# Will this change to a Trainium2 kernel pass its check?

The kernel runs 3 model parts in a row (siglip, confl, internlm) on the 8 cores of one Trainium2 chip. It is written with Tile and Bass and kept as a source tree under src/, which a build step joins into one file. The check builds it, runs it in the instruction-level simulator with the race detector on, and compares the outputs with a reference. The source before the change passes.

## The change

~~~diff
--- a/src/common/attention.py
+++ b/src/common/attention.py
@@ -4,20 +4,21 @@
 ACT = mybir.ActivationFunctionType
 AX = mybir.AxisListType
 COMBOS = 8
-PV = ((2, 3), (4, 7))
+SCORES = (0, 1, 3)
+PV = ((2, 2), (4, 7))
 def score(nc, a, s, n, i, q, k):
-    if n + i > 1:
-        nc.tensor.wait_ge(s.at_e, n + i - 1)
-    nc.tensor.matmul(a.f32(i % 2), q(i % 2, i // 2), k(i % 2), start=True, stop=True).then_inc(s.at_s, 1)
+    if n + i > 2:
+        nc.tensor.wait_ge(s.at_e, n + i - 2)
+    nc.tensor.matmul(a.f32(SCORES[i % 3]), q(i % 2, i // 2), k(i % 2), start=True, stop=True).then_inc(s.at_s, 1)
 def peak(nc, a, s, n, i):
     nc.vector.wait_ge(s.at_s, n + i + 1)
-    nc.vector.tensor_reduce(a["sm"][:, i % 4, 0:1], a.f32(i % 2), AX.X, ALU.max, negate=True).then_inc(s.at_m, 1)
+    nc.vector.tensor_reduce(a["sm"][:, i % 4, 0:1], a.f32(SCORES[i % 3]), AX.X, ALU.max, negate=True).then_inc(s.at_m, 1)
 def power(nc, a, s, n, i):
     sm = a["sm"][:, i % 4, :]
     nc.scalar.wait_ge(s.at_m, n + i + 1)
     if n + i > 2:
         nc.scalar.wait_ge(s.at_t, n + i - 2)
-    nc.scalar.activation(a["P"][:, i % 3, :], a.f32(i % 2), ACT.Exp, bias=sm[:, 0:1], accum_out=sm[:, 1:2]).then_inc(s.at_e, 1)
+    nc.scalar.activation(a["P"][:, i % 3, :], a.f32(SCORES[i % 3]), ACT.Exp, bias=sm[:, 0:1], accum_out=sm[:, 1:2]).then_inc(s.at_e, 1)
 def scale(nc, a, s, n, i):
     sm = a["sm"][:, i % 4, :]
     nc.vector.wait_ge(s.at_e, n + i + 1)
@@ -40,8 +41,8 @@
         nc.scalar.wait_ge(s.at_v, n + i - 1)
     nc.scalar.copy(a["PT"][:, i % 2, :], a.f32(5 + i % 2)).then_inc(s.at_c, 1)
 def region(a, i, dh, rows):
-    lo = rows * (i % 2)
-    return a.bank[PV[i // 4][i % 2]][lo : lo + dh, 0:256]
+    lo, col = rows * (i % 2), 0 if rows or i // 4 else 256 * (i % 2)
+    return a.bank[PV[i // 4][i % 2]][lo : lo + dh, col : col + 256]
 def weigh(nc, a, s, n, i, v, dh, rows):
     nc.tensor.wait_ge(s.at_c, n + i + 1)
     c0 = (i // 2 % 2) * 128
@@ -56,19 +57,21 @@
     score(nc, a, s, n, 0, q, k)
     peak(nc, a, s, n, 0)
     power(nc, a, s, n, 0)
-    score(nc, a, s, n, 1, q, k)
-    peak(nc, a, s, n, 1)
+    for i in (1, 2):
+        score(nc, a, s, n, i, q, k)
+        peak(nc, a, s, n, i)
     warm(nc, a, idle, PV[0][0])
     for i in range(COMBOS + 2):
         if i + 1 < COMBOS:
             power(nc, a, s, n, i + 1)
         if i < COMBOS:
             scale(nc, a, s, n, i)
-        if i in (5, 6):
-            out(nc, a, s, n, i - 3, mix, bias, dh, rows)
-        if i + 2 < COMBOS:
-            score(nc, a, s, n, i + 2, q, k)
-            peak(nc, a, s, n, i + 2)
+        if i == 6:
+            for j in (2, 3):
+                out(nc, a, s, n, j, mix, bias, dh, rows)
+        if i + 3 < COMBOS:
+            score(nc, a, s, n, i + 3, q, k)
+            peak(nc, a, s, n, i + 3)
         if 0 < i <= COMBOS:
             keep(nc, a, s, n, i - 1)
         if i > 1:
--- a/src/confl/attn.py
+++ b/src/confl/attn.py
@@ -3,6 +3,7 @@
 from src.confl.config import D, DH, W
 def run(nc, a, s, stream, n, outs, pieces, k0):
     nc.tensor.wait_ge(s.rot_dve, 7)
+    nc.tensor.wait_ge(s.rot_act, 4)
     rows = lambda hd: slice(64 * hd, 64 * hd + 64)
     q = lambda hd, t: a["qT"][:, hd, t * 128 : t * 128 + 128]
     k = lambda hd: a["kT"][:, 0, :]
@@ -10,8 +11,8 @@
     mix = lambda hd, h: a["mixT"][rows(hd), 0, h * 256 : h * 256 + 256]
     out = lambda h: project(nc, a, s, stream, h, outs, tuple(x + 2 * h * y for x, y in zip(pieces, (2, 1, 1))))
     half0 = out(0)
-    rest = lambda: (nc.tensor.wait_ge(s.rot_dve, 8), nc.tensor.wait_ge(s.rot_act, 4))
-    attention.run(nc, a, s, n, q, k, v, mix, lambda hd: 0.0, DH, 64, 5, {1: [rest], 8: half0[0:2], 9: half0[2:4]})
+    rest = lambda: nc.tensor.wait_ge(s.rot_dve, 8)
+    attention.run(nc, a, s, n, q, k, v, mix, lambda hd: 0.0, DH, 64, 5, {0: [rest], 8: half0[0:2], 9: half0[2:4]})
     own.seed(nc, a, s, 0, k0, W)
     mlp.down(out(1), {})
     own.seed(nc, a, s, 1, k0, W)
~~~

## Review

The change touches the attention pipeline in src/common/attention.py, its score banks, its semaphore thresholds and its output regions. What does the file look like before the change?

~~~text
$ cat -n src/common/attention.py | sed -n '1,80p'
1	from concourse import mybir
2	from src.common.warm import warm
3	ALU = mybir.AluOpType
4	ACT = mybir.ActivationFunctionType
5	AX = mybir.AxisListType
6	COMBOS = 8
7	PV = ((2, 3), (4, 7))
8	def score(nc, a, s, n, i, q, k):
9	    if n + i > 1:
10	        nc.tensor.wait_ge(s.at_e, n + i - 1)
11	    nc.tensor.matmul(a.f32(i % 2), q(i % 2, i // 2), k(i % 2), start=True, stop=True).then_inc(s.at_s, 1)
12	def peak(nc, a, s, n, i):
13	    nc.vector.wait_ge(s.at_s, n + i + 1)
14	    nc.vector.tensor_reduce(a["sm"][:, i % 4, 0:1], a.f32(i % 2), AX.X, ALU.max, negate=True).then_inc(s.at_m, 1)
15	def power(nc, a, s, n, i):
16	    sm = a["sm"][:, i % 4, :]
17	    nc.scalar.wait_ge(s.at_m, n + i + 1)
18	    if n + i > 2:
19	        nc.scalar.wait_ge(s.at_t, n + i - 2)
20	    nc.scalar.activation(a["P"][:, i % 3, :], a.f32(i % 2), ACT.Exp, bias=sm[:, 0:1], accum_out=sm[:, 1:2]).then_inc(s.at_e, 1)
21	def scale(nc, a, s, n, i):
22	    sm = a["sm"][:, i % 4, :]
23	    nc.vector.wait_ge(s.at_e, n + i + 1)
24	    nc.vector.reciprocal(sm[:, 2:3], sm[:, 1:2]).then_inc(s.at_r, 1)
25	    nc.gpsimd.wait_ge(s.at_r, n + i + 1)
26	    if n + i > 2:
27	        nc.gpsimd.wait_ge(s.at_t, n + i - 2)
28	    nc.gpsimd.tensor_scalar(a["inverse"][:, i % 3, :], a["ident"][:, :], sm[:, 2:3], None, ALU.mult).then_inc(s.at_p, 1)
29	def turn(nc, a, s, n, i):
30	    t, P, ps = nc.tensor, a["P"][:, i % 3, :], a.f32(5 + i % 2)
31	    t.wait_ge(s.at_p, n + i + 1)
32	    if n + i > 1:
33	        t.wait_ge(s.at_c, n + i - 1)
34	    for c in range(4):
35	        x = t.matmul(ps[:, c * 128 : c * 128 + 128], P[:, c * 128 : c * 128 + 128], a["inverse"][:, i % 3, :], start=True, stop=True, skip_group_check=True)
36	    x.then_inc(s.at_t, 1)
37	def keep(nc, a, s, n, i):
38	    nc.scalar.wait_ge(s.at_t, n + i + 1)
39	    if n + i > 1:
40	        nc.scalar.wait_ge(s.at_v, n + i - 1)
41	    nc.scalar.copy(a["PT"][:, i % 2, :], a.f32(5 + i % 2)).then_inc(s.at_c, 1)
42	def region(a, i, dh, rows):
43	    lo = rows * (i % 2)
44	    return a.bank[PV[i // 4][i % 2]][lo : lo + dh, 0:256]
45	def weigh(nc, a, s, n, i, v, dh, rows):
46	    nc.tensor.wait_ge(s.at_c, n + i + 1)
47	    c0 = (i // 2 % 2) * 128
48	    po = region(a, i, dh, rows)[:, c0 : c0 + 128]
49	    for c in range(4):
50	        x = nc.tensor.matmul(po, v(c, i % 2), a["PT"][:, i % 2, c * 128 : c * 128 + 128], start=c == 0, stop=c == 3, skip_group_check=True)
51	    x.then_inc(s.at_v, 1)
52	def out(nc, a, s, n, i, mix, bias, dh, rows):
53	    nc.vector.wait_ge(s.at_v, n + i + 1)
54	    nc.vector.tensor_scalar(mix(i % 2, i // 4), region(a, i, dh, rows), bias(i % 2), None, ALU.add).then_inc(s.at_x, 1)
55	def run(nc, a, s, n, q, k, v, mix, bias, dh, rows, idle, between):
56	    score(nc, a, s, n, 0, q, k)
57	    peak(nc, a, s, n, 0)
58	    power(nc, a, s, n, 0)
59	    score(nc, a, s, n, 1, q, k)
60	    peak(nc, a, s, n, 1)
61	    warm(nc, a, idle, PV[0][0])
62	    for i in range(COMBOS + 2):
63	        if i + 1 < COMBOS:
64	            power(nc, a, s, n, i + 1)
65	        if i < COMBOS:
66	            scale(nc, a, s, n, i)
67	        if i in (5, 6):
68	            out(nc, a, s, n, i - 3, mix, bias, dh, rows)
69	        if i + 2 < COMBOS:
70	            score(nc, a, s, n, i + 2, q, k)
71	            peak(nc, a, s, n, i + 2)
72	        if 0 < i <= COMBOS:
73	            keep(nc, a, s, n, i - 1)
74	        if i > 1:
75	            weigh(nc, a, s, n, i - 2, v, dh, rows)
76	            if i > COMBOS - 1:
77	                out(nc, a, s, n, i - 2, mix, bias, dh, rows)
78	        if i < COMBOS:
79	            turn(nc, a, s, n, i)
80	        for step in between.get(i, ()):
~~~

The file shows scores at banks 0 and 1 and PV at banks 2, 3, 4, 7. Open hazards: bank 3 shared with another tensor, out(2) reading bank 2 during weigh(3), at_e thresholds across runs, the moved rot waits. The file left open who else touches the attention banks and semaphores. Which lines in src set, wait on or clear the at_ and rot_ semaphores, or call attention.run?

~~~text
$ grep -rnE 'at_[a-z]\b|rot_|attention\.' src
src/common/attention.py:10:        nc.tensor.wait_ge(s.at_e, n + i - 1)
src/common/attention.py:11:    nc.tensor.matmul(a.f32(i % 2), q(i % 2, i // 2), k(i % 2), start=True, stop=True).then_inc(s.at_s, 1)
src/common/attention.py:13:    nc.vector.wait_ge(s.at_s, n + i + 1)
src/common/attention.py:14:    nc.vector.tensor_reduce(a["sm"][:, i % 4, 0:1], a.f32(i % 2), AX.X, ALU.max, negate=True).then_inc(s.at_m, 1)
src/common/attention.py:17:    nc.scalar.wait_ge(s.at_m, n + i + 1)
src/common/attention.py:19:        nc.scalar.wait_ge(s.at_t, n + i - 2)
src/common/attention.py:20:    nc.scalar.activation(a["P"][:, i % 3, :], a.f32(i % 2), ACT.Exp, bias=sm[:, 0:1], accum_out=sm[:, 1:2]).then_inc(s.at_e, 1)
src/common/attention.py:23:    nc.vector.wait_ge(s.at_e, n + i + 1)
src/common/attention.py:24:    nc.vector.reciprocal(sm[:, 2:3], sm[:, 1:2]).then_inc(s.at_r, 1)
src/common/attention.py:25:    nc.gpsimd.wait_ge(s.at_r, n + i + 1)
src/common/attention.py:27:        nc.gpsimd.wait_ge(s.at_t, n + i - 2)
src/common/attention.py:28:    nc.gpsimd.tensor_scalar(a["inverse"][:, i % 3, :], a["ident"][:, :], sm[:, 2:3], None, ALU.mult).then_inc(s.at_p, 1)
src/common/attention.py:31:    t.wait_ge(s.at_p, n + i + 1)
src/common/attention.py:33:        t.wait_ge(s.at_c, n + i - 1)
src/common/attention.py:36:    x.then_inc(s.at_t, 1)
src/common/attention.py:38:    nc.scalar.wait_ge(s.at_t, n + i + 1)
src/common/attention.py:40:        nc.scalar.wait_ge(s.at_v, n + i - 1)
src/common/attention.py:41:    nc.scalar.copy(a["PT"][:, i % 2, :], a.f32(5 + i % 2)).then_inc(s.at_c, 1)
src/common/attention.py:46:    nc.tensor.wait_ge(s.at_c, n + i + 1)
src/common/attention.py:51:    x.then_inc(s.at_v, 1)
src/common/attention.py:53:    nc.vector.wait_ge(s.at_v, n + i + 1)
src/common/attention.py:54:    nc.vector.tensor_scalar(mix(i % 2, i // 4), region(a, i, dh, rows), bias(i % 2), None, ALU.add).then_inc(s.at_x, 1)
src/common/sems.py:1:LOCAL = """zero up_pe up_act dn_pe dn_act dn_dve at_s at_m at_e at_r at_p at_t
src/common/sems.py:2:at_c at_v at_x con_pool con_dve col_act fin fin1 fin2 fin3 res_in
src/common/sems.py:4:v_act v_dve res_pe res_act vec_in cst_dve vec_pe vec_dve rot_pe rot_dve
src/common/sems.py:5:rot_act tab_pe tab_dve norm_in row_in glu_pe glu_act glu_dve cv_pe cv_dve cv_tr
src/confl/attn.py:5:    nc.tensor.wait_ge(s.rot_dve, 7)
src/confl/attn.py:13:    rest = lambda: (nc.tensor.wait_ge(s.rot_dve, 8), nc.tensor.wait_ge(s.rot_act, 4))
src/confl/attn.py:14:    attention.run(nc, a, s, n, q, k, v, mix, lambda hd: 0.0, DH, 64, 5, {1: [rest], 8: half0[0:2], 9: half0[2:4]})
src/confl/attn.py:21:    return mlp.steps(nc, a, s, h, pieces, D, lhs, [128], a["cw_o"], [(s.at_x, outs + 2 * h + 2)], stream.at(plan.WO), (1, 3))
src/confl/qkv.py:15:        t.wait_ge(s.rot_dve, 2)
src/confl/qkv.py:23:            h and t.wait_ge(s.rot_act, 1)
src/confl/qkv.py:26:        x.then_inc(s.rot_pe, 1)
src/confl/qkv.py:29:            v.wait_ge(s.rot_pe, 6 * h + i + 1)
src/confl/qkv.py:31:            v.tensor_scalar(raw[:, cols], a.f32(ACC[i], 256), vec("b_k" if i else "b_q"), 1.0 if i else SCALE, ALU.add, ALU.mult).then_inc(s.rot_dve, 1)
src/confl/qkv.py:33:            nc.scalar.wait_ge(s.rot_pe, 6 * h + 3)
src/confl/qkv.py:34:            nc.scalar.activation(a["vraw"][:, h, :], a.f32(ACC[2], 256), ACT.Identity, bias=vec("b_v")).then_inc(s.rot_act, 1)
src/confl/qkv.py:38:        t.wait_ge(s.rot_dve, 4 * h + i + 1)
src/confl/qkv.py:39:        t.matmul(a.f32(SWAP[i], 256), a["swap"][:, :], (a["qraw"], a["kraw"])[i][:, cols], start=True, stop=True).then_inc(s.rot_pe, 1)
src/confl/qkv.py:40:    t.wait_ge(s.rot_act, 2 * h + 1)
(49 lines in all)
~~~

attention.run is called at confl/attn.py line 14; the list stopped at 40 lines, so other callers are still open. rot_act is raised at confl/qkv.py line 34, and ACC and SWAP banks appear there. Which banks are they, and how do the PE, Vector and Scalar steps of confl/qkv.py order their reads?

~~~text
$ cat -n src/confl/qkv.py | sed -n '1,70p'
1	from concourse import mybir
2	from src.common import exchange, tokens
3	from src.confl import plan
4	from src.confl.config import K, SCALE
5	ALU = mybir.AluOpType
6	ACT = mybir.ActivationFunctionType
7	ACC, SWAP, VT = (0, 1, 4), (7, 2), 3
8	ORDER = ((0, 1), (1, 0))
9	def project(nc, a, s, stream, h, arrived, copies, vec, hooks={}):
10	    t, v, hall, w = nc.tensor, nc.vector, a[f"hall{h}"], a["cw_qkv"]
11	    cols = slice(h * 256, h * 256 + 256)
12	    for i in range(3):
13	        t.wait_ge(*stream.at(plan.WQ + i))
14	    if h:
15	        t.wait_ge(s.rot_dve, 2)
16	    def acc(i):
17	        return lambda c, start, stop: t.matmul(a.f32(ACC[i], 256), w[:, i, c, :], tokens.half(hall, c), start=start, stop=stop)
18	    both = exchange.chunks(nc, s, h, K, arrived, (acc(0), acc(1)))
19	    for i in range(3):
20	        if i < 2:
21	            x = next(both)
22	        else:
23	            h and t.wait_ge(s.rot_act, 1)
24	            for c in range(K):
25	                x = acc(i)(c, c == 0, c == K - 1)
26	        x.then_inc(s.rot_pe, 1)
27	        hooks.get(i, lambda: None)()
28	        if i < 2:
29	            v.wait_ge(s.rot_pe, 6 * h + i + 1)
30	            raw = a["qraw"] if i == 0 else a["kraw"]
31	            v.tensor_scalar(raw[:, cols], a.f32(ACC[i], 256), vec("b_k" if i else "b_q"), 1.0 if i else SCALE, ALU.add, ALU.mult).then_inc(s.rot_dve, 1)
32	        else:
33	            nc.scalar.wait_ge(s.rot_pe, 6 * h + 3)
34	            nc.scalar.activation(a["vraw"][:, h, :], a.f32(ACC[2], 256), ACT.Identity, bias=vec("b_v")).then_inc(s.rot_act, 1)
35	    t.wait_ge(s.dn_act, copies[0])
36	    t.wait_ge(s.dn_dve, copies[1])
37	    for i in ORDER[h]:
38	        t.wait_ge(s.rot_dve, 4 * h + i + 1)
39	        t.matmul(a.f32(SWAP[i], 256), a["swap"][:, :], (a["qraw"], a["kraw"])[i][:, cols], start=True, stop=True).then_inc(s.rot_pe, 1)
40	    t.wait_ge(s.rot_act, 2 * h + 1)
41	    for u in range(2):
42	        x = t.transpose(a.b16(VT, 256)[:, u * 128 : u * 128 + 128], a["vraw"][:, h, u * 128 : u * 128 + 128], a["ident"][:, :])
43	    x.then_inc(s.rot_pe, 1)
44	def clear(nc, a, s):
45	    nc.vector.wait_ge(s.at_s, 8)
46	    nc.vector.memset(a["qT"][64:128, 0, :], 0.0)
47	    nc.vector.memset(a["qT"][0:64, 1, :], 0.0)
48	def rotate(nc, a, s, h):
49	    v, cols = nc.vector, slice(h * 256, h * 256 + 256)
50	    for n, i in enumerate(ORDER[h]):
51	        raw, dst = ((a["qraw"], a["qT"]), (a["kraw"], a["kT"]))[i]
52	        t1 = a["rt"][:, i, :]
53	        v.wait_ge(s.rot_pe, 6 * h + 4 + n)
54	        v.tensor_tensor(t1, a.f32(SWAP[i], 256), a["sinT"][:, cols], ALU.mult)
55	        v.tensor_tensor(raw[:, cols], raw[:, cols], a["cosT"][:, cols], ALU.mult)
56	        v.drain()
57	        if i:
58	            v.tensor_tensor(dst[:, 0, cols], raw[:, cols], t1, ALU.add).then_inc(s.rot_dve, 1)
59	        else:
60	            v.tensor_tensor(dst[0:64, 0, cols], raw[0:64, cols], t1[0:64, :], ALU.add)
61	            v.tensor_tensor(dst[64:128, 1, cols], raw[64:128, cols], t1[64:128, :], ALU.add).then_inc(s.rot_dve, 1)
62	    nc.scalar.wait_ge(s.rot_pe, 6 * h + 6)
63	    nc.scalar.copy(a["V"][:, 2 * h : 2 * h + 2, 0:128], a.b16(VT, 256).rearrange("p (u e) -> p u e", u=2)).then_inc(s.rot_act, 1)
~~~

In confl/qkv.py bank 3 is VT, filled at line 42 and read at line 63, where rot_act is raised; SWAP[1] is bank 2, read at line 54. Which modules call attention, confl attn, rotate or own.seed, and which lines are they?

~~~text
$ grep -rnE 'attention|attn|rotate\(|own\.|qkv\.clear|import .*qkv|qkv\.' src
src/prologue.py:5:from src.siglip import entry, qkv
src/prologue.py:28:    qkv.clear(nc, a, s)
src/schedule.py:8:from src.confl import attn, chain, conv, ff, tables
src/schedule.py:10:from src.confl import qkv as cqkv
src/schedule.py:12:from src.internlm import qkv as iqkv
src/schedule.py:13:from src.siglip import attn as sattn
src/schedule.py:26:    out = lambda h, k: own.launch(nc, a, s, h, k, 256)
src/schedule.py:27:    keep = lambda h, k: own.save(nc, a, s, h, k, 256)
src/schedule.py:33:    sattn.run(nc, a, s, stream)
src/schedule.py:37:    own.launch(nc, a, s, 0, 0, 288)
src/schedule.py:42:    own.launch(nc, a, s, 1, 0, 288)
src/schedule.py:50:    cqkv.clear(nc, a, s)
src/schedule.py:66:    own.launch(nc, a, s, 0, 2, 256, False)
src/schedule.py:68:    own.seed(nc, a, s, 1, 2, 256)
src/schedule.py:71:    cqkv.project(nc, a, s, stream, 0, 3, (24, 8), C1, {0: lambda: got(1, 2, 0.5, True), 1: lambda: go(1, 2, 1)})
src/schedule.py:73:    cqkv.rotate(nc, a, s, 0)
src/schedule.py:75:    cqkv.project(nc, a, s, stream, 1, 3, (24, 8), C1)
src/schedule.py:77:    cqkv.rotate(nc, a, s, 1)
src/schedule.py:81:    attn.run(nc, a, s, stream, 8, 4, (32, 24, 8), 3)
src/schedule.py:84:    own.launch(nc, a, s, 0, 3, 256, False)
src/schedule.py:101:    iqkv.angles(nc, a)
src/schedule.py:108:        own.seed(nc, a, s, h, 4, 256)
src/schedule.py:123:        iqkv.fold(nc, a, s, stream, C(f"ilm_g{t}"), t)
src/schedule.py:126:    own.seed(nc, a, s, 1, 5, 256)
src/schedule.py:129:        own.average(nc, a, s, 1, 5)
src/schedule.py:146:    iqkv.project(nc, a, s, 6)
src/schedule.py:147:    iqkv.rotate(nc, a, s)
src/schedule.py:148:    scores.cached(nc, a, s, lambda: (own.seed(nc, a, s, 0, 5, 256), own.total(nc, a, s, 0, 5, 256)))
src/schedule.py:149:    scores.softmax(nc, a, s, lambda: own.add(nc, a, s, 0, 5, 256, 0.5))
src/schedule.py:150:    own.rows(nc, a, s, 0, own.place(a, 0, 5, 256))
src/schedule.py:156:    own.average(nc, a, s, 0, 5)
src/internlm/qkv.py:42:def rotate(nc, a, s):
src/confl/chain.py:5:    seeded or own.seed(nc, a, s, h, k, W)
src/confl/chain.py:6:    own.total(nc, a, s, h, k, W)
src/confl/chain.py:7:    own.update(nc, a, s, h, k, W, factor)
src/confl/chain.py:9:    v, t, x, y, ps = nc.vector, nc.tensor, a["xown"][:, h, :], a[f"y0_{h}"], a.f32(own.BANK + h, Ws)
src/confl/chain.py:10:    own.seed(nc, a, s, h, k, Ws)
src/confl/chain.py:11:    own.total(nc, a, s, h, k, Ws)
src/confl/chain.py:14:    v.tensor_tensor(y[:, :], ps, x[:, 0:Ws], own.ALU.add).then_inc(s.y_dve, 1)
src/confl/chain.py:22:    own.rows(nc, a, s, h, x[:, 0:W])
(69 lines in all)
~~~

The listing shows sattn.run at schedule.py line 33, cqkv.rotate at lines 73 and 77, and attn.run with n 8 at line 81; it stopped at 40 lines of 69. The first attention is still unread. What are the preloads and the waits of siglip/attn.py?

~~~text
$ cat -n src/siglip/attn.py | sed -n '1,30p'
1	from src.common import attention, exchange, mlp
2	from src.siglip import chain, plan
3	from src.siglip.config import D, DH
4	def run(nc, a, s, stream):
5	    q = lambda hd, t: a["qT"][:, hd, t * 128 : t * 128 + 128]
6	    k = lambda hd: a["kT"][:, hd, :]
7	    v = lambda c, hd: a["V"][:, c, hd * DH : hd * DH + DH]
8	    mix = lambda hd, h: a["mixT"][0:DH, hd, h * 256 : h * 256 + 256]
9	    for sem in (s.qk_dve, s.qk_act, s.v_act, s.v_dve):
10	        nc.tensor.wait_ge(sem, 2)
11	    for load in (plan.BO, plan.BD):
12	        nc.tensor.wait_ge(*stream.at(load))
13	    nc.vector.wait_ge(s.norm_in, 128)
14	    nc.gpsimd.wait_ge(s.v_pe, 4)
15	    exchange.credit(nc, s, s.free, *(a[n][:] for n in ("recv0", "recv1", "hall0", "hall1")))
16	    half0 = project(nc, a, s, stream, 0)
17	    half0.insert(0, lambda: nc.gpsimd.wait_ge(s.free, exchange.ARRIVE))
18	    attention.run(nc, a, s, 0, q, k, v, mix, lambda hd: a["qkvb"][0:DH, 4 + hd : 5 + hd], DH, 0, 5, {8: half0[0:4], 9: half0[4:7]})
19	    mlp.down(project(nc, a, s, stream, 1), {})
20	    chain.collect(nc, a, s, 0)
21	def project(nc, a, s, stream, h):
22	    lhs = lambda m, u: a["mixT"][:, m, h * 256 + u * 128 : h * 256 + u * 128 + 128]
23	    ready = [(s.at_x, 2 * h + 1), (s.at_x, 2 * h + 2)]
24	    return mlp.steps(nc, a, s, h, (6 * h, 2 * h, 4 * h), D, lhs, [128, 128], a["sw_o"], ready, stream.at(plan.WO), (1, 2, 4, 5))
~~~

siglip/attn.py awaits v_act and v_dve at lines 9 and 10, and prologue.py line 5 imports siglip/qkv. Which bank numbers does siglip/qkv.py use, and does one of them equal 3, the bank that score(2) writes before the loop?

~~~text
$ cat -n src/siglip/qkv.py | sed -n '1,80p'
1	from concourse import mybir
2	from src.siglip import plan
3	from src.siglip.config import DH, HEADS, K, QKV, SCALE
4	ALU = mybir.AluOpType
5	ACT = mybir.ActivationFunctionType
6	BANKS = (4, 7, 5, 6)
7	def clear(nc, a, s):
8	    nc.gpsimd.wait_ge(s.vec_pe, 2)
9	    for n in ("sw_o", "qT", "kT", "mixT"):
10	        x = nc.gpsimd.memset(a[n][64:128, :, :], 0.0)
11	    x.then_inc(s.zero, 1)
12	FOLD = (6, 6, 2)
13	def fold(nc, a, s, stream, part):
14	    t, w, ps, bias = nc.tensor, a["sw_qkv"], a.f32(FOLD[part], 6), a["biasA"]
15	    t.wait_ge(s.col_act, 1)
16	    t.wait_ge(*stream.at(plan.WQ + part))
17	    if part == 2:
18	        t.wait_ge(s.n1_evd, 3)
19	    for hd in range(HEADS):
20	        out = ps[0:DH, 2 * part + hd : 2 * part + hd + 1]
21	        for c in range(K):
22	            x = t.matmul(out, w[:, part, c, hd * DH : hd * DH + DH], bias[:, c : c + 1], start=c == 0, stop=c == K - 1, skip_group_check=True)
23	    part and x.then_inc(s.fold_pe, 1)
24	def scale(nc, a, s, stream, i):
25	    nc.vector.wait_ge(s.col_act, 1)
26	    nc.vector.wait_ge(*stream.at(plan.WQ + i))
27	    gain = a["gainA"][:, :].unsqueeze(2).broadcast_to([128, K, QKV])
28	    nc.vector.tensor_tensor(a["sg_qkv"][:, i, :, :], a["sw_qkv"][:, i, :, :], gain, ALU.mult).then_inc(s.fold_w, 1)
29	def scale_k(nc, a, s, stream):
30	    nc.scalar.wait_ge(s.col_act, 1)
31	    nc.scalar.wait_ge(*stream.at(plan.WK))
32	    for c in range(K):
33	        x = nc.scalar.activation(a["sg_qkv"][:, 1, c, :], a["sw_qkv"][:, 1, c, :], ACT.Copy, scale=a["gainA"][:, c : c + 1])
34	    x.then_inc(s.fold_k, 1)
35	def biases(nc, a, s, cols, v):
36	    part = slice(4, 6) if v else slice(0, 4)
37	    nc.vector.wait_ge(s.fold_pe, 1 + v)
38	    nc.vector.tensor_tensor(a["qkvb"][0:DH, part], a.f32(FOLD[2 * v], 6)[0:DH, part], cols[0:DH, part], ALU.add).then_inc(s.fold_dve, 1)
39	def keys(nc, a, s, h):
40	    t, h1, w = nc.tensor, a["h1"], a["sg_qkv"]
41	    t.wait_ge(s.n1_act, 2 * h + 2)
42	    t.wait_ge(s.n1_evd, 2 * h + 2)
43	    for g in range(4):
44	        i, hd = g // 2, g % 2
45	        t.wait_ge(*((s.fold_w, 1), (s.fold_k, 1))[i])
46	        if g == 3 and h == 0:
47	            t.wait_ge(s.fold_dve, 1)
48	        ps = a.f32(BANKS[g])[0:DH, h * 256 : h * 256 + 256]
49	        for c in range(K):
50	            x = t.matmul(ps, w[:, i, c, hd * DH : hd * DH + DH], h1[:, c, h * 256 : h * 256 + 256], start=c == 0, stop=c == K - 1, skip_group_check=True)
51	        x.then_inc(s.qk_pe, 1)
52	def keep(nc, a, s):
53	    nc.vector.wait_ge(s.fold_dve, 1)
54	    for eng in (nc.vector, nc.scalar, nc.tensor):
55	        eng.wait_ge(s.zero, 1)
56	    for g in range(4):
57	        i, hd = g // 2, g % 2
58	        ps, b = a.f32(BANKS[g])[0:DH, :], a["qkvb"][0:DH, g : g + 1]
59	        if i:
60	            nc.scalar.wait_ge(s.fold_dve, 1)
61	            nc.scalar.wait_ge(s.qk_pe, 5 + g)
62	            nc.scalar.activation(a["kT"][0:DH, hd, :], ps, ACT.Identity, bias=b).then_inc(s.qk_act, 1)
63	        else:
64	            nc.vector.wait_ge(s.qk_pe, 5 + g)
65	            nc.vector.tensor_scalar(a["qT"][0:DH, hd, :], ps, b, SCALE, ALU.add, ALU.mult).then_inc(s.qk_dve, 1)
66	def values(nc, a, s):
67	    t, h1, w = nc.tensor, a["h1"], a["sg_qkv"]
68	    t.wait_ge(s.fold_w, 2)
69	    t.wait_ge(s.fold_dve, 2)
70	    for u in range(4):
71	        ps = a.f32((u + 2) % 4, QKV)
72	        if u == 2:
73	            t.wait_ge(s.res_act, 2)
74	        for c in range(K):
75	            x = t.matmul(ps, h1[:, c, u * 128 : u * 128 + 128], w[:, 2, c, :], start=c == 0, stop=c == K - 1)
76	        x.then_inc(s.v_pe, 1)
77	        eng, sem = ((nc.scalar, s.v_act), (nc.vector, s.v_dve))[u % 2]
78	        eng.wait_ge(s.v_pe, u + 1)
79	        (eng.tensor_copy if u % 2 else eng.copy)(a["V"][:, u, 0:QKV], ps).then_inc(sem, 1)
~~~

siglip/qkv.py values() uses banks 2, 3, 0 and 1, whose reads raise v_act and v_dve, both awaited at attn.py lines 9 and 10, so bank 3 is free for score(2) there. Bank 2 is still in doubt: out(2) may read it while weigh(3) writes it. What does the library source hold on PSUM bank access, pending zero regions and race checks?

~~~text
$ grep -rnE '[Rr]ace.?[Dd]etect|psum.*(bank|zero)|zero.?region|skip_group_check|bank.*(collision|conflict|hazard)|pending_zero' lib/concourse
(library or docs, not printed)
~~~

The lib hits pointed to race_detector.pyi lines 2, 75, 112 and 241. What does race_detector.pyi say about ordering on one engine and about PSUM granularity?

~~~text
$ cat -n lib/concourse/race_detector.pyi | sed -n '1,80p'
(library or docs, not printed)
~~~

race_detector.pyi lines 44 to 49 describe a bank conflict class for two engines in one bank and one 32-partition quadrant with no order, bytes aside. Which lines of the docs folder speak of race conditions, drain on one engine, or concurrent PSUM bank access?

~~~text
$ grep -rnE 'race (condition|detector)|\bdrain\b|PSUM bank.*(same|both|concurrent|simultan|fatal)|(same|one) (PSUM )?bank' docs
(library or docs, not printed)
~~~

How do the docs state the exact conditions of that bank conflict class?

~~~text
$ grep -rnE 'PSUM_COLLISION|PsumBankConflict|bank collision|quadrant' docs/trainium-docs/memories/02-psum.md
(library or docs, not printed)
~~~

The same class needs partitions of both accesses. siglip/attn.py uses DH with rows 0 and confl/attn.py uses DH with rows 64. What values have DH and D in both config files?

~~~text
$ grep -rnE '\b(DH|D|QKV|K|HEADS|W)\b.*=' src
src/internlm/config.py:2:K = 8
src/internlm/plan.py:3:W = (40, 41, 43, 44, 45, 46)
src/internlm/plan.py:25:            stream.load(nc.sync, W[2 * i + t], out, w[1024 * t : 1024 * t + 1024, :].rearrange("(p c) n -> p c n", c=8))
src/common/mlp.py:29:def steps(nc, a, s, h, n, D, lhs, sizes, w, ready, loaded, dve=(), later=None):
src/common/vectors.py:29:    W = out.shape[1]
src/common/vectors.py:31:        row = ap[g * W : g * W + W].rearrange("(r w) -> r w", r=1)
src/common/own.py:21:        t.matmul(ps, a["ident32"][:, :], a["xown"][:, h, 0:W], start=True, stop=False, skip_group_check=True)
src/common/own.py:22:    t.matmul(ps, ones(a, h, k)[1][:, :], a["brow"][:, BIAS[k], 0:W], start=not direct, stop=False, skip_group_check=True)
src/common/own.py:28:            i = t.matmul(ps[32 * g : 32 * g + 32, :], sel[:, u, :], recv[:, u, g * W : g * W + W], start=False, stop=u == 1, skip_group_check=True)
src/common/own.py:37:def update(nc, a, s, h, k, W, factor=1.0):
src/common/own.py:58:    v, xn, tmp, K = nc.vector, a[f"xn{h}"][:, 0:W], a[f"tmp{h}"][:, 0:W], W // 32
src/common/own.py:64:    v.transpose(a[f"hsend{h}"][:, 0:W].rearrange("p (c t) -> p c t", c=K), xn.rearrange("p (q c) -> p c q", c=K)).then_inc(s.own_dve[h], 1)
src/common/own.py:68:def launch(nc, a, s, h, k, W, hold=True):
src/confl/config.py:1:D, K, W = 1024, 8, 256
src/confl/config.py:2:DH, HEADS = 64, 2
src/siglip/config.py:1:D, K, W = 1152, 9, 288
src/siglip/config.py:2:DH, HEADS, QKV = 72, 2, 144
src/siglip/plan.py:32:    put(WO, a["sw_o"][0:DH, :, :], g("w_o").rearrange("(h p) n -> p h n", p=DH))
src/siglip/qkv.py:22:            x = t.matmul(out, w[:, part, c, hd * DH : hd * DH + DH], bias[:, c : c + 1], start=c == 0, stop=c == K - 1, skip_group_check=True)
src/siglip/qkv.py:50:            x = t.matmul(ps, w[:, i, c, hd * DH : hd * DH + DH], h1[:, c, h * 256 : h * 256 + 256], start=c == 0, stop=c == K - 1, skip_group_check=True)
src/siglip/qkv.py:62:            nc.scalar.activation(a["kT"][0:DH, hd, :], ps, ACT.Identity, bias=b).then_inc(s.qk_act, 1)
src/siglip/entry.py:49:            i = nc.tensor.matmul(ps[32 * g : 32 * g + 32, :], a["ident"][r, r], a["x64"][r, W * g : W * g + W], start=True, stop=True, skip_group_check=True)
~~~

The grep pointed to memories/02-psum.md lines 183 to 206, and siglip/config.py line 2 gives DH 72, so heads 0 and 1 of the first attention share quadrants. What do those lines demand of two engines in one bank, and do reads count?

~~~text
$ cat -n docs/trainium-docs/memories/02-psum.md | sed -n '183,208p'
(library or docs, not printed)
~~~

The page says unordered accesses of two engines to one bank and quadrant raise the conflict whatever their bytes. Bank 3 is closed in both attentions, and in the first attention out(2) has no order against weigh(3) in bank 2. How does the changed kernel fare in the check?

## Verdict

1. The change adds bank 3 as a third score slot, puts heads 0 and 1 of half 0 in bank 2, and moves out(2) from i=5 to i=6, where out(3) already stood.
2. Bank 3: siglip/attn.py lines 9-10 await v_act and v_dve, raised after the values() reads. In confl, the new rot_act 4 wait covers the VT copy (confl/qkv.py line 63). Closed.
3. Score reuse: score(i) awaits at_e n+i-2, the Exp of i-3. Across runs, turn(7) awaits at_p, reached through at_r and at_e. Closed.
4. The rot_dve 8 wait stands before score(4), the first reader of qT's second half. Closed.
5. Bank 2, confl: rows=64, DH=64, so the heads keep to different quadrants. Closed.
6. Bank 2, siglip: rows=0, DH=72, so both heads use partitions 0-71, at different columns. Before, weigh(3) wrote bank 3. Now out(2) awaits only at_v 3, while weigh(3) raises at_v 4. Ahead of out(2), scale(6) awaits at_e 7; power(6) awaits at_t 4, and turn(3) precedes weigh(3). Score(7), behind peak(7), precedes it too. Nothing orders the pair; 02-psum.md line 206 makes that a PsumBankConflict whatever the bytes.
7. Whether a wait passes on more than its target stays open. Point 6 weighs most: data race.

Forecast: data race.

## The check

~~~text
tile_stack_siglip_confl_internlm.py: 41 modules, 1532 lines
E   concourse.bass_interp.WorkerRaceCondition: Worker process crashed during simulation: 1 (exit code 1), 2 (exit code 1), 3 (exit code 1), 4 (exit code 1), 5 (exit code 1), 6 (exit code 1), 7 (exit code 1), 8 (exit code 1)
E   Worker 1 raised bass_rust.PsumBankConflict: PSUM bank conflict (core 0): DVE READ(bank2) and the earlier PE WRITE(bank2) both use PSUM bank 2, partitions 0-31, and nothing orders them: the earlier instruction is PE instruction #285 and engine DVE is only synchronized with PE instructions through #277. Two engines may not access one 2048-byte PSUM bank within the same 32-partition quadrant at the same time, reads included and whether or not their bytes overlap (here partitions 0-71 on PE and 0-71 on DVE): the bank is one single-ported RAM per partition and the hardware does not arbitrate. On trn2 the NEFF runs to completion and NRT reports TRAINIUM_NC_ERROR_TYPE_PSUM_COLLISION (NRT_EXEC_COMPLETED_WITH_ERR, code 1004), a colliding read can return corrupted data and a colliding Activation or DVE write is mostly dropped; measured for every pairing of a PE write, an Activation read or write and a DVE read or write in one block, clean across quadrants and across banks. Order the two with a semaphore wait, or put them on different banks. (neuron-cc's scheduler fences such pairs, in a pa
E   Prior Instruction I-945 :  PE Matmult out=[dt.float32@bank2_set+384:[[512, 72], [1, 128]]] in=[dt.bfloat16@timed_kernel/PT_150_set+896:[[1024, 128], [1, 128]], dt.bfloat16@timed_kernel/V_148_set+504:[[576, 128], [1, 72]]] start_tensor_calc=False stop_tensor_calc=True tile_size=(128, 128) tile_position=(0, 0)  update:S[at_v]++1 layer=timed_kernel
E   Current Instruction I-961 : DVE TensorScalarPtr wait:S[at_v]>=3 out=[dt.bfloat16@timed_kernel/mixT_151_set:[[1024, 72], [1, 256]]] in=[dt.float32@bank2_set:[[512, 72], [1, 256]], dt.float32@timed_kernel/qkvb_109_set+4:[[6, 72], [1, 1]]] op0=AluOpType.add reverse0=False op1=AluOpType.bypass reverse1=False apply_transpose=False is_tensor_scalar_addr=False is_scalar_tensor_tensor=False is_tensor_tensor_scan=False negate_second_output=False  update:S[at_x]++1 layer=timed_kernel
E   Prior WRITE AP: PhysicalAccessPattern(ap=[[512, 72], [1, 128]], offset=384, dtype=dt.float32, dynamic_ap_info=None, memref='bank2', memsetref='bank2_set', shape_register=None, bass_ap=None)
E   Current READ AP: PhysicalAccessPattern(ap=[[512, 72], [1, 256]], offset=0, dtype=dt.float32, dynamic_ap_info=None, memref='bank2', memsetref='bank2_set', shape_register=None, bass_ap=None)
E   Prior Instruction Traceback:
E     File "test_sim_stack_siglip_confl_internlm.py", line 1161, in test_tile_stack_siglip_confl_internlm
E       _rtest()
E     File "test_sim_stack_siglip_confl_internlm.py", line 867, in test_tile_stack_siglip_confl_internlm
E       _ret = tile_stack_siglip_confl_internlm_kernel(tc, ins, outs)
E     File "src/main.py:6, in tile_stack_siglip_confl_internlm_kernel
E       schedule__run(tc, ins, outs)
E     File "src/schedule.py:173, in schedule__run
E       schedule__blocks(nc, a, s, stream, vs, vc, vt, full)
E     File "src/schedule.py:33, in schedule__blocks
E       siglip_attn__run(nc, a, s, stream)
E     File "src/siglip/attn.py:18, in siglip_attn__run
E       common_attention__run(nc, a, s, 0, q, k, v, mix, lambda hd: a["qkvb"][0:siglip_config__DH, 4 + hd : 5 + hd], siglip_config__DH, 0, 5, {8: half0[0:4], 9: half0[4:7]})
E     File "src/common/attention.py:78, in common_attention__run
E       common_attention__weigh(nc, a, s, n, i - 2, v, dh, rows)
E     File "src/common/attention.py:51, in common_attention__weigh
E       x = nc.tensor.matmul(po, v(c, i % 2), a["PT"][:, i % 2, c * 128 : c * 128 + 128], start=c == 0, stop=c == 3, skip_group_check=True)
E   Current Instruction Traceback:
E     File "test_sim_stack_siglip_confl_internlm.py", line 1161, in test_tile_stack_siglip_confl_internlm
E       _rtest()
E     File "test_sim_stack_siglip_confl_internlm.py", line 867, in test_tile_stack_siglip_confl_internlm
E       _ret = tile_stack_siglip_confl_internlm_kernel(tc, ins, outs)
E     File "src/main.py:6, in tile_stack_siglip_confl_internlm_kernel
E       schedule__run(tc, ins, outs)
E     File "src/schedule.py:173, in schedule__run
E       schedule__blocks(nc, a, s, stream, vs, vc, vt, full)
E     File "src/schedule.py:33, in schedule__blocks
E       siglip_attn__run(nc, a, s, stream)
E     File "src/siglip/attn.py:18, in siglip_attn__run
E       common_attention__run(nc, a, s, 0, q, k, v, mix, lambda hd: a["qkvb"][0:siglip_config__DH, 4 + hd : 5 + hd], siglip_config__DH, 0, 5, {8: half0[0:4], 9: half0[4:7]})
E     File "src/common/attention.py:71, in common_attention__run
E       common_attention__out(nc, a, s, n, j, mix, bias, dh, rows)
E     File "src/common/attention.py:55, in common_attention__out
E       nc.vector.tensor_scalar(mix(i % 2, i // 4), common_attention__region(a, i, dh, rows), bias(i % 2), None, common_attention__ALU.add).then_inc(s.at_x, 1)
E   (The other workers' errors are in this exception's `raised`, and on stderr.)
1 failed
~~~

## Finding the cause

The check failed with PsumBankConflict on bank 2: the DVE read of out(2) at attention.py line 55 has no order against the PE write of weigh(3) at line 51 in the siglip run. Does a vector wait for all four weighs of half 0, placed before out(2), let the check pass?

The message names DVE I-961, the read of bank 2 by out(2) that waits at_v>=3, and PE I-945, the write of bank 2 at column 384 that ends weigh(3). Both use partitions 0-71, and DVE knows PE through instruction #277 while the write is #285. The change set it off with PV = ((2, 2), (4, 7)) and the region column 256 * (i % 2): with rows 0, heads 0 and 1 share bank 2, where weigh(3) wrote bank 3 before. out(j) still waits for its own combo alone, at_v n + j + 1, so out(2) may start after weigh(2) while weigh(3), the fourth increment, still writes. Moving out(2) to i == 6, where out(3) already stood, does not order it behind weigh(3). The vector engine needs at_v n + 4 before the first of the two reads.

~~~diff
--- a/src/common/attention.py
+++ b/src/common/attention.py
@@ -67,6 +67,7 @@
         if i < COMBOS:
             scale(nc, a, s, n, i)
         if i == 6:
+            nc.vector.wait_ge(s.at_v, n + 4)
             for j in (2, 3):
                 out(nc, a, s, n, j, mix, bias, dh, rows)
         if i + 3 < COMBOS:
~~~

The check likely passes: weigh(3) is issued at i=5, ahead of the wait and without needing it, so no cycle arises. The siglip step 0, which overwrites bank 2 after at_x 1, is likely ordered behind out(3) through scale(7), at_r, at_p and turn(7).

~~~text
tile_stack_siglip_confl_internlm.py: 41 modules, 1533 lines
Relative error of output 0 in the simulator: 3.649e-03
Relative error of output 1 in the simulator: 4.975e-03
Relative error of output 2 in the simulator: 6.490e-03
1 passed
~~~

## Why

In the changed src/common/attention.py, PV = ((2, 2), (4, 7)) and the new region column put both siglip heads' half-0 outputs in bank 2, on partitions 0-71 and at different columns. out(2) awaited at_v 3, which weigh(2) raises; weigh(3) raises the fourth. The check reported PsumBankConflict between weigh(3)'s PE write, #285, and out(2)'s DVE read, while DVE was synchronized with PE through #277. With the single added line nc.vector.wait_ge(s.at_v, n + 4) ahead of out(2), the check passed.

In these runs, the check failed when out(2) read one siglip head's half-0 output after its own weigh but unordered with the other head's later weigh into the same bank and partitions; it passed with the heads in separate banks, and in the shared bank once both weighs were awaited.

Read before the verdict: src/common/attention.py:1-80, src/confl/qkv.py:1-70, src/siglip/attn.py:1-30, src/siglip/qkv.py:1-80, lib/concourse/race_detector.pyi:1-80, docs/trainium-docs/memories/02-psum.md:183-208.
